# Will this change to a Trainium2 kernel pass its check?

The kernel runs 3 model parts in a row (glmedge, zamba, falcon3) on the 8 cores of one Trainium2 chip. It is written with Tile and Bass and kept as a source tree under src/, which a build step joins into one file. The check builds it, runs it in the instruction-level simulator with the race detector on, and compares the outputs with a reference. The source before the change passes.

## The change

~~~diff
--- a/src/glmedge/mlp.py
+++ b/src/glmedge/mlp.py
@@ -38,14 +38,14 @@
             k.tables.use(SILU_SET)
             pipe.piece(products, used, evacuate)
         yield 2 * HALF * len(halves) * EACH
-def turn_hidden(k, g, i, half):
-    if half == 0:
-        g.hid_t[i] = k.arena.tile(HID_T, [P, BLOCKS, P], BF16, "hid_t", i)
-    bank = k.arena.single("hid_t", BF16)[:].rearrange("p (n f) -> p n f", n=8)
-    turn(k.nc, k.consts, bank, [g.hid[i, half][:, m * P : m * P + P] for m in range(BLOCKS // 2)])
-    to = g.hid_t[i][:, half * BLOCKS // 2 : (half + 1) * BLOCKS // 2, :]
-    (k.nc.scalar.copy if half else k.nc.vector.tensor_copy)(to, bank[:, : BLOCKS // 2, :])
-    yield HALF
+def turn_hidden(k, g, i):
+    g.hid_t[i] = k.arena.tile(HID_T, [P, BLOCKS, P], BF16, "hid_t", i)
+    for half in range(2):
+        bank = k.arena.single("hid_t", BF16)[:].rearrange("p (n f) -> p n f", n=8)
+        turn(k.nc, k.consts, bank, [g.hid[i, half][:, m * P : m * P + P] for m in range(BLOCKS // 2)])
+        to = g.hid_t[i][:, half * BLOCKS // 2 : (half + 1) * BLOCKS // 2, :]
+        (k.nc.scalar.copy if half else k.nc.vector.tensor_copy)(to, bank[:, : BLOCKS // 2, :])
+        yield 500
 def down(k, g, i):
     pipe, hid_t = k.pipe, g.hid_t[i]
     partial = k.arena.tile(PARTIAL, [P, CORES, OWN + 2], BF16, "partial", i)
--- a/src/schedule.py
+++ b/src/schedule.py
@@ -52,20 +52,21 @@
     z.make_constants()
     f.make_constants()
     sides, keys_0 = [], Side(keys.turn_keys(k, f, 0), 8000)
+    k.stream.need("down")
     for i in range(3):
+        turned = Side(mlp.turn_hidden(k, g, i), 3000)
         if i < 2:
-            loom.weave(mlp.gate_up(k, g, i + 1, (0,)), keys_0, *sides)
+            loom.weave(mlp.gate_up(k, g, i + 1, (0,)), turned, keys_0, *sides)
         else:
             drain(keys_0)
             z.start()
             loom.until(lambda: 0 in z.row, *sides)
-            k.stream.need("states")
-            loom.weave(inproj.project_steps_and_states(k, z, 0), *sides)
-        k.stream.need("down")
-        loom.weave(mlp.turn_hidden(k, g, i, 0))
-        loom.weave(mlp.turn_hidden(k, g, i, 1))
+            k.stream.need("values")
+            loom.weave(inproj.project_steps_and_states(k, z, 0), turned, *sides)
+            loom.weave(inproj.project_values(k, z, 0, (0, 1)), turned, *sides)
+        loom.until(lambda: turned.done, turned, *sides)
         loom.weave(mlp.down(k, g, i), *sides)
-        sides.append(Side(finished(k, g, z, i), 3000 if i < 2 else 0))
+        sides.append(Side(finished(k, g, z, i)))
         if i < 2:
             loom.weave(mlp.gate_up(k, g, i + 1, (1,)), keys_0, *sides)
     return sides
@@ -94,11 +95,10 @@
         rest = sides + ends
         if i:
             loom.until(lambda: i in z.row, *rest)
-            loom.weave(inproj.project_steps_and_states(k, z, i), *filter(None, [before]), *rest)
+            loom.weave(inproj.project_steps_and_states(k, z, i), before, *rest)
         first = Side(chain.decays_and_links(k, z, i))
-        k.stream.need("values")
-        loom.weave(inproj.project_values(k, z, i, (0, 1)), *filter(None, [before]), first, *rest)
-        if before:
+        if i:
+            loom.weave(inproj.project_values(k, z, i, (0, 1)), before, first, *rest)
             loom.until(lambda: before.done, before, first, *rest)
             k.stream.need("out")
             loom.weave(out.project_out(k, z, i - 1), first, *rest)
~~~

## Review

The change moves turn_hidden, the stream.need calls and the value projection. In which order does src/schedule.py run the parts around the changed lines, and where do the stream.need calls stand?

~~~text
$ cat -n src/schedule.py | sed -n '1,80p'
1	from concourse import mybir
2	from src.common.weave import Side, drain
3	from src.falcon3 import chain as falcon3_chain, keys, rope as falcon3_rope
4	from src.falcon3.plan import Falcon3
5	from src.glmedge import attention, finish as glmedge_finish, mlp, prologue, qkv, wo
6	from src.glmedge.plan import Glmedge
7	from src.zamba import chain, finish as zamba_finish, inproj, out
8	from src.zamba.plan import Zamba
9	ENGINES = {getattr(mybir.EngineType, name) for name in ("PE", "Activation", "DVE", "Pool", "SP")}
10	def loads(k, g, z, f):
11	    g.load_first()
12	    g.load_rest()
13	    for layer in (g, z, f):
14	        layer.load_vectors()
15	def attention_part(k, g):
16	    loom, due = k.loom, k.exchange.due
17	    loom.weave(prologue.first_norm(k, g, 0))
18	    attend = []
19	    for i in range(3):
20	        norm = Side(prologue.first_norm(k, g, i + 1) if i < 2 else iter(()))
21	        loom.weave(qkv.project(k, g, i), norm, *attend)
22	        drain(norm)
23	        if i == 0:
24	            g.load_own()
25	            k.vectors.load()
26	        attend.append(Side(attention.attend(k, g, i)))
27	    loom.until(lambda: attend[1].done, *attend)
28	    loom.reach(due["a", 0], *attend)
29	    k.vectors.turn()
30	    loom.weave(wo.attention_out(k, g, 0), attend[2])
31	    norm = Side(wo.second_norm(k, g, 0))
32	    loom.until(lambda: norm.done, norm, attend[2])
33	    loom.reach(due["a", 1], attend[2])
34	    loom.weave(wo.attention_out(k, g, 1), attend[2])
35	    norm = Side(wo.second_norm(k, g, 1))
36	    loom.until(lambda: norm.done and attend[2].done, norm, attend[2])
37	    def last_tile():
38	        yield k.exchange.left(("a", 2))
39	        yield from wo.attention_out(k, g, 2, side=True)
40	        yield from wo.second_norm(k, g, 2)
41	        yield from mlp.factor(k, g, 2)
42	    return Side(last_tile())
43	def mlp_part(k, g, z, f, last):
44	    loom = k.loom
45	    first, second = Side(mlp.factor(k, g, 0)), Side(mlp.factor(k, g, 1))
46	    loom.until(lambda: first.done, first, last)
47	    k.stream.need("gate and up")
48	    loom.weave(mlp.gate_up(k, g, 0, (0, 1)), second, last)
49	    k.read_rank()
50	    z.load_weights()
51	    loom.until(lambda: last.done and second.done, second, last)
52	    z.make_constants()
53	    f.make_constants()
54	    sides, keys_0 = [], Side(keys.turn_keys(k, f, 0), 8000)
55	    for i in range(3):
56	        if i < 2:
57	            loom.weave(mlp.gate_up(k, g, i + 1, (0,)), keys_0, *sides)
58	        else:
59	            drain(keys_0)
60	            z.start()
61	            loom.until(lambda: 0 in z.row, *sides)
62	            k.stream.need("states")
63	            loom.weave(inproj.project_steps_and_states(k, z, 0), *sides)
64	        k.stream.need("down")
65	        loom.weave(mlp.turn_hidden(k, g, i, 0))
66	        loom.weave(mlp.turn_hidden(k, g, i, 1))
67	        loom.weave(mlp.down(k, g, i), *sides)
68	        sides.append(Side(finished(k, g, z, i), 3000 if i < 2 else 0))
69	        if i < 2:
70	            loom.weave(mlp.gate_up(k, g, i + 1, (1,)), keys_0, *sides)
71	    return sides
72	def finished(k, g, z, i):
73	    end = glmedge_finish.finish(k, g, i)
74	    while i not in g.x2:
75	        yield next(end)
76	    after = next(end, 0)
77	    yield k.exchange.left(("b", i)) + (8000, 9000, 5000)[i]
78	    yield from inproj.factors(k, z, i)
79	    if after:
80	        yield 1000
~~~

Lines 62 and 64 call stream.need for "states" and "down"; the change hoists "down" before the loop at line 55 and replaces "states" by "values". What does the remainder of src/schedule.py do with the sides?

~~~text
$ cat -n src/schedule.py | sed -n '80,123p'
80	        yield 1000
81	        yield from end
82	def zamba_part(k, g, z, f, sides):
83	    loom = k.loom
84	    turned = Side(keys.turn_keys(k, f, 1))
85	    ends, before = [turned], None
86	    def first_output():
87	        yield from zamba_finish.finish(k, z, 0, g.x2[0])
88	        yield 3000
89	        while not turned.done:
90	            yield 500
91	        falcon3_rope.spread_zero(k, f)
92	        yield from falcon3_chain.decode(k, f, z.x3[0])
93	    for i in range(3):
94	        rest = sides + ends
95	        if i:
96	            loom.until(lambda: i in z.row, *rest)
97	            loom.weave(inproj.project_steps_and_states(k, z, i), *filter(None, [before]), *rest)
98	        first = Side(chain.decays_and_links(k, z, i))
99	        k.stream.need("values")
100	        loom.weave(inproj.project_values(k, z, i, (0, 1)), *filter(None, [before]), first, *rest)
101	        if before:
102	            loom.until(lambda: before.done, before, first, *rest)
103	            k.stream.need("out")
104	            loom.weave(out.project_out(k, z, i - 1), first, *rest)
105	            ends.append(Side(first_output() if i == 1 else zamba_finish.finish(k, z, i - 1, g.x2[i - 1])))
106	            rest = sides + ends
107	        loom.weave(inproj.project_values(k, z, i, (2, 3)), first, *rest)
108	        before = Side(chain.values_and_mix(k, z, i))
109	        k.stream.need("gate")
110	        loom.weave(inproj.project_gate(k, z, i), first, before, *rest)
111	        loom.until(lambda: first.done, first, before, *rest)
112	    loom.until(lambda: before.done, before, *ends)
113	    loom.weave(out.project_out(k, z, 2), *ends)
114	    k.root.store()
115	    ends.append(Side(zamba_finish.finish(k, z, 2, g.x2[2])))
116	    loom.until(lambda: all(side.done for side in sides + ends), *sides, *ends)
117	def run(k):
118	    g, z, f = Glmedge(k), Zamba(k), Falcon3(k)
119	    with k.tc.manual_schedule(engines=ENGINES):
120	        loads(k, g, z, f)
121	        sides = mlp_part(k, g, z, f, attention_part(k, g))
122	        f.load_weights()
123	        zamba_part(k, g, z, f, sides)
~~~

The need calls moved by the change belong to the stream, src/common/stream.py. What does need issue, in which order, and what do the weight loads wait on?

~~~text
$ cat -n src/common/stream.py | sed -n '1,58p'
1	from collections import deque
2	from concourse import mybir
3	from src.common.arena import Place
4	from src.common.types import BF16, P
5	DEPTH, RUN = 16, 512
6	RATE = 190.0
7	BEHIND = mybir.DependencyInfo(mybir.DependencyClass.Sync, mybir.DependencyReason.DATA)
8	class Stream:
9	    def __init__(self, k):
10	        self.k, self.turn, self.queue = k, 0, deque()
11	        self.ring = [k.tc.alloc_semaphore(f"stream_{n}") for n in range(DEPTH)]
12	        self.mark = None
13	    def load(self, tile, *pieces, run=RUN):
14	        sem = self.ring[self.turn % DEPTH]
15	        self.turn += 1
16	        with self.k.tc.tile_critical(name=f"load_{self.turn}", done={(sem, 16 * len(pieces)): [tile]}) as section:
17	            for dst, src in pieces:
18	                self.k.nc.sync.dma_start(dst, src, max_dma_last_dim=run).then_inc(sem, 16)
19	        return section
20	    def add(self, label, tile, *pieces, run=RUN):
21	        self.queue.append((label, tile, pieces, run))
22	    def _next(self):
23	        _, tile, pieces, run = self.queue.popleft()
24	        section = self.load(tile, *pieces, run=run)
25	        if self.mark:
26	            self.k.tc.add_manual_dep(section, self.mark, BEHIND, reason="the stream follows PE")
27	        return sum(dst.nbytes() for dst, _ in pieces)
28	    def flow(self):
29	        while True:
30	            yield self._next() / RATE if self.queue else 500
31	    def need(self, label):
32	        while any(one[0] == label for one in self.queue):
33	            self._next()
34	class Weight:
35	    VIEWS = {"tile": "(n p) c -> p n c", "run": "(p n) c -> p n c", "pair": "(r p j) c -> p r j c"}
36	    def __init__(self, k, place, name, rows, columns, each, order="tile"):
37	        self.k, self.each, self.order, self.tiles = k, each, order, []
38	        for first in range(0, rows // P, each):
39	            at = Place(place.region, place.offset + first * columns * 2)
40	            self.tiles.append(k.arena.tile(at, [P, each, columns], BF16, f"{name}_{first}"))
41	    def loads(self, source):
42	        pairs = self.order == "pair"
43	        view = source.rearrange(self.VIEWS[self.order], p=P, **({"j": 2} if pairs else {}))
44	        step = self.each // 2 if pairs else self.each
45	        for i, tile in enumerate(self.tiles):
46	            to = tile[:].rearrange("p (r j) c -> p r j c", j=2) if pairs else tile[:]
47	            yield tile, (to, view[:, i * step : i * step + step])
48	    def add(self, label, source):
49	        for tile, piece in self.loads(source):
50	            self.k.stream.add(label, tile, piece)
51	    def __getitem__(self, at):
52	        n, columns = at if isinstance(at, tuple) else (at, slice(None))
53	        return self.tiles[n // self.each][:, n % self.each, columns]
54	    def tiles_of(self, first, last):
55	        return self.tiles[first // self.each : -(-last // self.each)]
56	def in_turn(*each):
57	    for loads in zip(*each):
58	        yield from loads
~~~

stream.py line 3 imports from src/common/arena.py, from which hid_t and its PSUM bank are taken in the changed turn_hidden. How are tiles placed there, and what does single return?

~~~text
$ cat -n src/common/arena.py | sed -n '1,61p'
1	from typing import NamedTuple
2	from concourse.bass import MemoryType
3	from src.common.types import BF16, F32, P
4	REGIONS = {
5	    "gate_up": 49152,
6	    "down": 24576,
7	    "qkv": 16384,
8	    "wo": 8192,
9	    "zin": 37120,
10	    "ring_a": 3 * 4128,
11	    "ring_b": 3 * 4128,
12	    "small_x": 1024,
13	    "const": 4288,
14	    "resid": 6784,
15	    "partial": 2 * 4128,
16	    "temp_a": 9216,
17	    "temp_b": 23072,
18	}
19	BANK = 2048
20	class Place(NamedTuple):
21	    region: str
22	    offset: int
23	    size: int = 0
24	    copies: int = 1
25	    def at(self, i):
26	        return START[self.region] + self.offset + (i % self.copies) * self.size
27	def starts():
28	    at, out = 0, {}
29	    for name, size in REGIONS.items():
30	        assert size % 32 == 0, name
31	        out[name] = at
32	        at += size
33	    return out
34	START = starts()
35	class Arena:
36	    MAIN, SIDE, SINGLE = (0, 2), (4,), (6, 7)
37	    def __init__(self, tc, stack):
38	        self.sbuf = stack.enter_context(tc.sbuf_pool(name="arena", bufs=1))
39	        self.psum = stack.enter_context(tc.psum_pool(name="banks", bufs=1))
40	        self.turn = {self.MAIN: 0, self.SIDE: 0, self.SINGLE: 0}
41	    def tile(self, place, shape, dtype, name, i=0):
42	        width = 4 if dtype == F32 else 2
43	        for n in shape[1:]:
44	            width *= n
45	        end = place.offset + (place.size * place.copies if place.size else width)
46	        assert end <= REGIONS[place.region] and (not place.size or width <= place.size), (name, end, width)
47	        return self.sbuf.tile(list(shape), dtype, name=f"{name}_{i}", offset=place.at(i))
48	    def _banks(self, name, slots, size, dtype):
49	        self.turn[slots] += 1
50	        at = slots[(self.turn[slots] - 1) % len(slots)] * BANK
51	        return self.psum.tile([P, size // (4 if dtype == F32 else 2)], dtype, name=name, offset=at)
52	    def pair(self, name):
53	        self.turn[self.MAIN] += 1
54	        at = self.MAIN[(self.turn[self.MAIN] - 1) % len(self.MAIN)]
55	        return [self.psum.tile([P, 512], F32, name=f"{name}_{n}", offset=(at + n) * BANK) for n in range(2)]
56	    def main(self, n, name):
57	        return self.psum.tile([P, 512], F32, name=name, offset=n * BANK)
58	    def wide(self, name):
59	        return self._banks(name, self.SIDE, 2 * BANK, F32)
60	    def single(self, name, dtype=F32):
61	        return self._banks(name, self.SINGLE, BANK, dtype)
~~~

src/common/weave.py is imported by src/schedule.py at line 2. How do Side, drain and the loom choose which generator emits next?

~~~text
$ cat -n src/common/weave.py | sed -n '1,33p'
1	COLUMNS_PER_NS = 1.5
2	class Side:
3	    def __init__(self, steps, wait=0):
4	        self.steps, self.wait, self.done = steps, wait, False
5	    def pass_time(self, ns):
6	        self.wait -= ns
7	        while not self.done and self.wait <= 0:
8	            wait = next(self.steps, None)
9	            self.done, self.wait = wait is None, wait or 0
10	    def drain(self):
11	        for _ in self.steps:
12	            pass
13	        self.done = True
14	def drain(*sides):
15	    for side in sides:
16	        side.drain()
17	class Loom:
18	    def __init__(self):
19	        self.clock, self.stream = 0, None
20	    def _pass_time(self, ns, sides):
21	        self.clock += ns
22	        for side in sides:
23	            side.pass_time(ns)
24	    def weave(self, main, *sides):
25	        for columns in main:
26	            ns = columns / COLUMNS_PER_NS
27	            self._pass_time(ns, sides)
28	            self.stream.pass_time(ns)
29	    def until(self, ready, *sides):
30	        while not ready():
31	            self._pass_time(250, sides)
32	    def reach(self, time, *sides):
33	        self.until(lambda: self.clock >= time, *sides)
~~~

The arena places each SBUF tile at Place.at(i), modulo copies, and single alternates PSUM banks 6 and 7 (lines 26, 36, 61); Side.pass_time runs steps as emitted columns pass. What do the other parts of mlp.py read of hid, hid_t and the PSUM banks?

~~~text
$ cat -n src/glmedge/mlp.py | sed -n '1,59p'
1	from src.common.exchange import sums
2	from src.common.norms import rstd_of_parts
3	from src.common.residual import PARTIAL
4	from src.common.tables import SILU as SILU_SET
5	from src.common.transposes import turn
6	from src.common.types import ACT, ALU, BF16, CORES, KT, OWN, P, TILES, WIDTH
7	from src.glmedge.config import EPS, HIDDEN
8	from src.glmedge.plan import FACTORS, HID, HID_T, SILU
9	HALF, BLOCKS = HIDDEN // 2, HIDDEN // P
10	EACH = 4
11	def factor(k, g, i):
12	    yield k.exchange.left(("b", i))
13	    g.factor[i] = g.stat(i, place=FACTORS)
14	    rstd_of_parts(k, g.factor[i][:], sums(k.exchange.b[i][:]), WIDTH, EPS)
15	def gate_up(k, g, i, halves):
16	    nc, pipe, factor = k.nc, k.pipe, g.factor[i]
17	    banks = {half: [k.arena.main(2 * half + n, "gate_up") for n in range(2)] for half in halves}
18	    silu = {half: k.arena.tile(SILU, [P, HALF], BF16, "silu", half) for half in halves}
19	    for half in halves:
20	        g.hid[i, half] = k.arena.tile(HID, [P, HALF], BF16, "hid", 2 * i + half)
21	    def evacuate():
22	        for count, half in enumerate(halves, 1):
23	            gate, up = banks[half]
24	            pipe.act(lambda: nc.scalar.activation(silu[half][:], gate[:, :HALF], ACT.Silu, scale=factor[:]))
25	            out = g.hid[i, half][:]
26	            pipe.dve(lambda: nc.vector.scalar_tensor_tensor(out, up[:, :HALF], factor[:], silu[half][:], ALU.mult, ALU.mult), after_act=count)
27	        finished = [factor, *(t for half in halves for t in (*banks[half], silu[half], g.hid[i, half]))]
28	        return {(pipe.by_act, len(halves)): [], (pipe.by_dve, len(halves)): finished}
29	    for first in range(0, KT, EACH):
30	        products = [
31	            (bank[:, :HALF], k.exchange.operand(i, n), w[n, slice(half * HALF, half * HALF + HALF)], n == 0, n == KT - 1)
32	            for n in range(first, first + EACH) for half in halves for bank, w in zip(banks[half], (g.gate, g.up))
33	        ]
34	        used = [k.exchange.b[i], *(t for w in (g.gate, g.up) for t in w.tiles_of(first, first + EACH))]
35	        if first + EACH < KT:
36	            pipe.piece(products, used + [bank for half in halves for bank in banks[half]])
37	        else:
38	            k.tables.use(SILU_SET)
39	            pipe.piece(products, used, evacuate)
40	        yield 2 * HALF * len(halves) * EACH
41	def turn_hidden(k, g, i, half):
42	    if half == 0:
43	        g.hid_t[i] = k.arena.tile(HID_T, [P, BLOCKS, P], BF16, "hid_t", i)
44	    bank = k.arena.single("hid_t", BF16)[:].rearrange("p (n f) -> p n f", n=8)
45	    turn(k.nc, k.consts, bank, [g.hid[i, half][:, m * P : m * P + P] for m in range(BLOCKS // 2)])
46	    to = g.hid_t[i][:, half * BLOCKS // 2 : (half + 1) * BLOCKS // 2, :]
47	    (k.nc.scalar.copy if half else k.nc.vector.tensor_copy)(to, bank[:, : BLOCKS // 2, :])
48	    yield HALF
49	def down(k, g, i):
50	    pipe, hid_t = k.pipe, g.hid_t[i]
51	    partial = k.arena.tile(PARTIAL, [P, CORES, OWN + 2], BF16, "partial", i)
52	    for c in range(4):
53	        bank = k.arena.main(2 + c % 2 if c < 2 or i == TILES - 1 else c % 2, "down")
54	        out = partial[:, 2 * c : 2 * c + 2, :OWN]
55	        products = [(bank[:], hid_t[:, m, :], g.down[m, slice(512 * c, 512 * c + 512)], m == 0, m == BLOCKS - 1) for m in range(BLOCKS)]
56	        evacuate = lambda: pipe.copy_out(c % 2, out, bank[:].rearrange("p (s c) -> p s c", s=2), [bank, partial])
57	        pipe.piece(products, [hid_t, *g.down.tiles], evacuate)
58	        yield 512 * BLOCKS
59	    k.exchange.scatter(("a", i), k.exchange.a[i][:, :, :OWN], partial[:, :, :OWN])
~~~

The arena places hid_t by a constant HID_T that arena.py does not define. Where does src/glmedge/plan.py place HID_T and the other glmedge tiles, and with how many copies?

~~~text
$ cat -n src/glmedge/plan.py | sed -n '1,63p'
1	from concourse import bass
2	from src.common.arena import Place
3	from src.common.stream import Weight, in_turn
4	from src.common.types import BF16, F32, KT, OWN, P, TILES, WIDTH
5	from src.glmedge.config import HIDDEN, NAME
6	WQ, WK, WV = Place("qkv", 0), Place("qkv", 8192), Place("qkv", 12288)
7	WO, GATE, UP, DOWN = Place("wo", 0), Place("gate_up", 0), Place("gate_up", 24576), Place("down", 0)
8	X, X_OWN = Place("down", 0, 4096, TILES), Place("zin", 32768)
9	COS, SIN, GAIN, GAIN_RAW = (Place("const", at) for at in (3456, 3648, 3840, 3904))
10	STATS, FACTORS = Place("temp_b", 14080, 32, 16), Place("const", 4064, 32, TILES)
11	QK, TURNED_QK, BY_COS, BY_SIN = (Place("temp_b", at) for at in (0, 1536, 2304, 3072))
12	V, K_T, Q_T = Place("temp_b", 3840, 256, TILES), Place("temp_b", 4608), Place("temp_b", 5376, 512, 2)
13	PROBS, PROBS_T, MIXED = Place("temp_b", 6400, 1536, 2), Place("temp_b", 9472, 1536, 2), Place("temp_b", 12544, 512, TILES)
14	SILU, HID, HID_T = Place("temp_a", 0, 768, 2), Place("temp_a", 1536, 768, 4), Place("temp_a", 4608, 1536, 2)
15	AT_ONCE = 16
16	class Glmedge:
17	    def __init__(self, k):
18	        self.k, self.w = k, k.of(NAME)
19	        tile = k.arena.tile
20	        self.x = [tile(X, [P, WIDTH], BF16, "x", i) for i in range(TILES)]
21	        self.x_own = tile(X_OWN, [P, TILES, OWN], BF16, "x_own")
22	        self.wq, self.wk, self.wv = (Weight(k, at, name, WIDTH, n, 8, "run") for at, name, n in ((WQ, "wq", 256), (WK, "wk", P), (WV, "wv", P)))
23	        self.wo = Weight(k, WO, "wo", WIDTH, OWN, 8)
24	        self.gate, self.up = (Weight(k, at, name, WIDTH, HIDDEN, 2, "pair") for at, name in ((GATE, "gate"), (UP, "up")))
25	        self.down = Weight(k, DOWN, "down", HIDDEN, WIDTH, 1)
26	        self.cos, self.sin = tile(COS, [P, TILES, 32], BF16, "cos"), tile(SIN, [P, TILES, 32], BF16, "sin")
27	        self.k_t = tile(K_T, [P, TILES * P], BF16, "k_t")
28	        self.v, self.x1, self.factor, self.qk, self.hid, self.hid_t = {}, {}, {}, {}, {}, {}
29	        self.rounded, self.x2 = {}, {}
30	    def stat(self, n, width=1, place=STATS):
31	        return self.k.arena.tile(place, [P, width], F32, "stat", n)
32	    def load_first(self):
33	        k, w = self.k, self.w
34	        load = lambda *args: k.stream.load(*args, run=4096)
35	        load(self.x[0], (self.x[0][:], w["x"][:P, :]))
36	        raw = k.arena.tile(GAIN_RAW, [P, KT], BF16, "gain_raw")
37	        self.gain = k.arena.tile(GAIN, [P, KT], F32, "gain")
38	        load(raw, (raw[:], w["g_a"].rearrange("(p n) -> p n", p=P)))
39	        k.nc.vector.tensor_copy(self.gain[:], raw[:])
40	        first, second = zip(*(tuple(weight.loads(w[name])) for weight, name in ((self.wq, "w_q"), (self.wk, "w_k"), (self.wv, "w_v"))))
41	        for tile, piece in first:
42	            load(tile, piece)
43	        load(self.x[1], (self.x[1][:], w["x"][P : 2 * P, :]))
44	        for tile, piece in second:
45	            load(tile, piece)
46	        for tile, name in ((self.cos, "cos"), (self.sin, "sin")):
47	            load(tile, (tile[:], w[name].rearrange("(i p) c -> p i c", p=P)))
48	        load(self.x[2], (self.x[2][:], w["x"][2 * P :, :]))
49	    def load_vectors(self):
50	        self.k.vectors.pair("g_m", self.w["g_m"])
51	    def load_own(self):
52	        own = self.w["x"][:, bass.ds(self.k.early_rank * OWN, OWN)].rearrange("(i p) c -> p i c", p=P)
53	        self.k.nc.gpsimd.dma_start(self.x_own[:], own)
54	    def load_rest(self):
55	        k, w = self.k, self.w
56	        for tile, piece in self.wo.loads(w["w_o"]):
57	            k.stream.load(tile, piece)
58	        for n, (tile, piece) in enumerate(in_turn(self.gate.loads(w["w_gate"]), self.up.loads(w["w_up"]))):
59	            if n < AT_ONCE:
60	                k.stream.load(tile, piece)
61	            else:
62	                k.stream.add("gate and up", tile, piece)
63	        self.down.add("down", w["w_down"])
~~~

The arena regions gate_up, down, zin, temp_a and temp_b are shared across layers. Where does src/zamba/plan.py place its weights and temporaries, and which labels enter the stream and in which order?

~~~text
$ cat -n src/zamba/plan.py | sed -n '1,78p'
1	from concourse import bass
2	from src.common.arena import Place
3	from src.common.stream import Weight
4	from src.common.types import ALU, BF16, F32, KT, P, TILES, TOKENS, WIDTH
5	from src.zamba.config import ALL_CHANNELS, CHANNELS, GROUPS, HEADS, NAME, STATE, TAPS
6	WZ, WVAL, WBC, WDT, WO = Place("zin", 0), Place("zin", 16384), Place("zin", 32768), Place("zin", 36864), Place("qkv", 0)
7	SKIP = Place("const", 3936)
8	U, INTER, TAPS_D, SKIP_D = (Place("temp_b", at) for at in (0, 3872, 14592, 19712))
9	VAL_T, GATED = Place("temp_b", 4896), Place("temp_b", 4896)
10	PUT, GET = Place("temp_b", 5920, 256, TILES), Place("temp_b", 6688)
11	VAL_DT, MIX_T, DECAYED = Place("temp_b", 6944), Place("temp_b", 6944), Place("temp_b", 7968, 1024, 2)
12	STEPS, FADE, CROSS = Place("temp_b", 10016), Place("temp_b", 10016), Place("temp_b", 12064)
13	FACTOR_ROW, DIAGONAL, DECAYS = Place("temp_b", 12832, 512, 2), Place("temp_b", 13856), Place("temp_b", 14368)
14	SILU_Z, SMALL, STATS = Place("temp_b", 20736, 1024, 2), Place("temp_b", 22784, 32, 5), Place("temp_b", 14464, 32, 4)
15	TILES_U = CHANNELS // P + 1
16	class Zamba:
17	    def __init__(self, k):
18	        self.k, self.w = k, k.of(NAME)
19	        self.put, self.get, self.decayed, self.factor, self.silu_z, self.dt, self.log = {}, {}, {}, {}, {}, {}, {}
20	        self.fade, self.decays, self.cross, self.row, self.steps, self.u_bank, self.val_t, self.gated, self.mix_t = {}, {}, {}, {}, {}, {}, {}, {}, {}
21	        self.x3 = {}
22	    def small(self, n, name, dtype=F32):
23	        return self.k.arena.tile(SMALL, [P, HEADS], dtype, name, n)
24	    def stat(self, n):
25	        return self.k.arena.tile(STATS, [P, 1], F32, "zstat", n)
26	    def parts(self, rank):
27	        group = rank // 2 * STATE
28	        starts = (rank * CHANNELS, ALL_CHANNELS + group, ALL_CHANNELS + GROUPS * STATE + group)
29	        return [bass.ds(start, width) for start, width in zip(starts, (CHANNELS, STATE, STATE))]
30	    def load_vectors(self):
31	        w, v = self.w, self.k.vectors
32	        v.pair("g_a_zamba", w["g_a"])
33	        v.column("g_o", w["g_o"].rearrange("(n c) -> n c", c=P))
34	        def rows(view):
35	            values, put, get = (w["taps"][:, columns] for columns in self.parts(self.k.early_rank))
36	            for m in range(TILES_U - 1):
37	                yield view[TAPS * m : TAPS * m + TAPS, :], values[:, m * P : m * P + P]
38	            yield view[TAPS * m + TAPS :, :STATE], put
39	            yield view[TAPS * m + TAPS :, STATE:], get
40	        v.columns("taps", TAPS * TILES_U, rows)
41	        for name in ("dt_bias", "a_log", "skip"):
42	            v.spread(name, w[name][:])
43	    def make_constants(self):
44	        k, nc, v = self.k, self.k.nc, self.k.vectors
45	        self.bias, self.rate = v.on_all("dt_bias"), v.on_all("a_log")
46	        k.tables.exp(self.rate, self.rate)
47	        nc.vector.tensor_scalar_mul(self.rate, self.rate, -1.0)
48	        skip = k.arena.tile(SKIP, [P, CHANNELS // P], F32, "skip")
49	        for half in range(2):
50	            rows = slice(half * STATE, half * STATE + STATE)
51	            nc.vector.tensor_copy(skip[rows, :], v.on_all("skip")[rows, half::2])
52	        self.skip_d = self._diagonals(SKIP_D, skip[:], "skip_d")
53	        self.taps_d = self._diagonals(TAPS_D, v["taps"], "taps_d")
54	    def start(self):
55	        self.u = self.k.arena.tile(U, [P, TILES_U, TAPS - 1 + TOKENS], BF16, "u")
56	        self.k.nc.vector.memset(self.u[:, :, : TAPS - 1], 0.0)
57	    def _diagonals(self, place, columns, name):
58	        n = columns.shape[1]
59	        out = self.k.arena.tile(place, [P, n, P], BF16, name)
60	        ident = self.k.consts.ident[:].unsqueeze(1).to_broadcast([P, n, P])
61	        self.k.nc.gpsimd.tensor_tensor(out[:], ident, columns.unsqueeze(2).to_broadcast([P, n, P]), ALU.mult)
62	        return out
63	    def load_weights(self):
64	        k, w, add = self.k, self.w, self.k.stream.add
65	        self.wz, self.wval = (Weight(k, at, name, WIDTH, CHANNELS, 2, "pair") for at, name in ((WZ, "wz"), (WVAL, "wval")))
66	        self.wdt = k.arena.tile(WDT, [P, KT, HEADS], BF16, "wdt")
67	        self.wbc = k.arena.tile(WBC, [P, KT, 2 * STATE], BF16, "wbc")
68	        values, put, get = (w["w_u"][:, columns] for columns in self.parts(k.rank))
69	        rows, tiles = "(r p j) c -> p r j c", "p (r j) c -> p r j c"
70	        both = ((put, slice(0, STATE)), (get, slice(STATE, 2 * STATE)))
71	        by_j = lambda t, order, j: t.rearrange(order, j=2, **({"p": P} if order == rows else {}))[:, :, j]
72	        add("states", self.wdt, *((by_j(self.wdt[:], tiles, j), by_j(w["w_dt"], rows, j)) for j in range(2)))
73	        add("states", self.wbc, *((by_j(self.wbc[:, :, at], tiles, j), by_j(source, rows, j)) for source, at in both for j in range(2)))
74	        for tile, (dst, src) in self.wval.loads(values):
75	            add("values", tile, *((dst[:, :, j], src[:, :, j]) for j in range(2)))
76	        self.wz.add("gate", w["w_z"])
77	        self.wo = Weight(k, WO, "zwo", CHANNELS, WIDTH, 1)
78	        self.wo.add("out", w["w_o"])
~~~

The changed loop calls inproj.project_steps_and_states and, newly, inproj.project_values before mlp.down. What do these generators read, write and set in src/zamba/inproj.py?

~~~text
$ cat -n src/zamba/inproj.py | sed -n '1,53p'
1	from src.common.exchange import sums
2	from src.common.norms import rstd_of_parts
3	from src.common.types import ALU, BF16, F32, KT, P, WIDTH
4	from src.zamba.config import CHANNELS, EPS, HEADS, TAPS
5	from src.zamba.plan import DIAGONAL, FACTOR_ROW, SILU_Z, TILES_U
6	def factors(k, z, i):
7	    nc = k.nc
8	    factor = z.factor[i] = z.stat(i)
9	    rstd_of_parts(k, factor[:], sums(k.exchange.b[i][:]), WIDTH, EPS)
10	    diagonal = k.arena.tile(DIAGONAL, [P, 2, P], BF16, "diagonal", i)
11	    nc.vector.tensor_scalar_mul(diagonal[:, 0, :], k.consts.ident[:], factor[:])
12	    nc.vector.scalar_tensor_tensor(diagonal[:, 1, :], k.consts.ident[:], factor[:], diagonal[:, 0, :], ALU.mult, ALU.subtract)
13	    yield 1500
14	    bank = k.arena.single("factor_row")
15	    for part in range(2):
16	        nc.tensor.matmul(bank[:, :P], k.consts.ones[:], diagonal[:, part, :], start=part == 0, stop=part == 1)
17	    z.row[i] = k.arena.tile(FACTOR_ROW, [P, P], F32, "factor_row", i)
18	    nc.scalar.copy(z.row[i][:], bank[:, :P])
19	def to_tokens(k, z, i, row, tiles):
20	    count = tiles.stop - tiles.start
21	    raw = z.u_bank[i][tiles.start // (TILES_U - 1)][:, : count * P].rearrange("p (m f) -> p m f", m=count)
22	    out = z.u[:, tiles, TAPS - 1 + i * P : TAPS - 1 + i * P + P]
23	    k.nc.vector.tensor_tensor(out, raw, row[:].unsqueeze(1).to_broadcast([P, count, P]), ALU.mult)
24	def project_steps_and_states(k, z, i):
25	    nc = k.nc
26	    z.u_bank[i] = [k.arena.main(n, f"u{n}") for n in range(2)]
27	    bank = z.u_bank[i][1]
28	    z.steps[i] = bank[:, P : P + HEADS]
29	    for n in range(KT):
30	        k.stream.mark = nc.tensor.matmul(z.steps[i], k.exchange.operand(i, n), z.wdt[:, n, :], start=n == 0, stop=n == KT - 1).ins.name
31	        yield 50
32	    for n in range(KT):
33	        k.stream.mark = nc.tensor.matmul(bank[:, :P], z.wbc[:, n, :], k.exchange.operand(i, n), start=n == 0, stop=n == KT - 1).ins.name
34	        yield P
35	    to_tokens(k, z, i, z.row[i], slice(TILES_U - 1, TILES_U))
36	def project_values(k, z, i, tiles):
37	    bank = z.u_bank[i][0]
38	    for m in tiles:
39	        for n in range(KT):
40	            w = z.wval[n, m * P : m * P + P]
41	            to = bank[:, m * P : m * P + P]
42	            k.stream.mark = k.nc.tensor.matmul(to, w, k.exchange.operand(i, n), start=n == 0, stop=n == KT - 1).ins.name
43	            yield P
44	    if m == TILES_U - 2:
45	        to_tokens(k, z, i, z.row[i], slice(0, TILES_U - 1))
46	def project_gate(k, z, i):
47	    bank = k.arena.main(2, "z")
48	    for n in range(KT):
49	        to = bank[:, :CHANNELS]
50	        k.stream.mark = k.nc.tensor.matmul(to, k.exchange.operand(i, n), z.wz[n], start=n == 0, stop=n == KT - 1).ins.name
51	        yield CHANNELS
52	    z.silu_z[i] = k.arena.tile(SILU_Z, [P, CHANNELS], BF16, "silu_z", i)
53	    k.tables.silu(z.silu_z[i][:], bank[:, :CHANNELS], scale=z.factor[i][:])
~~~

The hazards: stream.need for "down" and "values" earlier over DOWN/X and zin bytes; HID and HID_T slots; PSUM banks 0 to 3 and 6, 7 with u_bank held during down. The chain sides in src/schedule.py lines 98 and 108 now get fewer woven columns before the second starts, since "first" is no longer woven with tiles (0, 1) at i = 0. What does src/zamba/chain.py emit in decays_and_links and values_and_mix?

~~~text
$ cat -n src/zamba/chain.py | sed -n '1,26p'
1	from src.zamba.conv import convolve_states, convolve_values
2	from src.zamba.decay import fades, step_sizes
3	from src.zamba.link import links
4	from src.zamba.mix import mix, values_by_token
5	from src.zamba.out import turn_gated
6	def decays_and_links(k, z, i):
7	    while i and i - 1 not in z.gated:
8	        yield 300
9	    steps = step_sizes(k, z, i)
10	    yield 4500
11	    fades(k, z, i, steps)
12	    yield 1000
13	    convolve_states(k, z, i)
14	    yield 2500
15	    links(k, z, i)
16	def values_and_mix(k, z, i):
17	    yield 1200
18	    convolve_values(k, z, i)
19	    yield 1500
20	    with_dt = values_by_token(k, z, i)
21	    yield 1200
22	    while i not in z.silu_z:
23	        yield 300
24	    mix(k, z, i, with_dt)
25	    yield 2000
26	    turn_gated(k, z, i)
~~~

At i = 0 convolve_values can now be emitted before fades and convolve_states, and the emission order of values_by_token and links may change. STEPS and FADE are both placed at temp_b 10016 and VAL_T and GATED at 4896 (src/zamba/plan.py lines 9 and 12). Which tiles do the functions of src/zamba/mix.py read and place, including VAL_DT, GATED and INTER?

~~~text
$ cat -n src/zamba/mix.py | sed -n '1,37p'
1	from src.common.transposes import turn
2	from src.common.types import ALU, BF16, P, TILES
3	from src.zamba.config import CHANNELS, HEAD, HEADS
4	from src.zamba.plan import DECAYED, GATED, INTER, TILES_U, VAL_DT
5	def scaled(k, out, values, factors, on=None):
6	    by_head = lambda v: v.rearrange("p (h e) -> p h e", h=HEADS)
7	    (on or k.nc.vector).tensor_tensor(by_head(out), by_head(values), factors.unsqueeze(2).to_broadcast([P, HEADS, HEAD]), ALU.mult)
8	def values_by_token(k, z, i):
9	    bank = k.arena.single("val", BF16)
10	    turn(k.nc, k.consts, bank[:].rearrange("p (n f) -> p n f", n=8), [z.val_t[i][:, m, :] for m in range(TILES_U - 1)])
11	    with_dt = k.arena.tile(VAL_DT, [P, CHANNELS], BF16, "val_dt", i)
12	    scaled(k, with_dt[:], bank[:, :CHANNELS], z.dt[i][:])
13	    return with_dt
14	def mix(k, z, i, with_dt):
15	    nc = k.nc
16	    both = k.arena.wide("mix")
17	    own, before = both[:, :CHANNELS], both[:, 512:]
18	    for m in range(TILES_U - 1):
19	        nc.tensor.matmul(own[:, m * P : m * P + P], z.val_t[i][:, m, :], z.skip_d[:, m, :], start=m == 0, stop=False, skip_group_check=True)
20	    for h in range(HEADS):
21	        at = slice(h * HEAD, h * HEAD + HEAD)
22	        nc.tensor.matmul(own[:, at], z.fade[i][:, h, :], with_dt[:, at], start=False, stop=h == HEADS - 1, skip_group_check=True)
23	    gated = z.gated[i] = k.arena.tile(GATED, [P, CHANNELS], BF16, "gated", i)
24	    if i:
25	        for j in range(i):
26	            nc.tensor.matmul(before, z.cross[i][:, j, :], z.decayed[j][:], start=j == 0, stop=j == i - 1)
27	        inter = k.arena.tile(INTER, [P, CHANNELS], BF16, "inter", i)
28	        scaled(k, inter[:], before, z.decays[i][:, 1, :])
29	        nc.vector.tensor_tensor(inter[:], own, inter[:], ALU.add)
30	        nc.vector.tensor_tensor(gated[:], inter[:], z.silu_z[i][:], ALU.mult)
31	    else:
32	        nc.vector.tensor_tensor(gated[:], own, z.silu_z[i][:], ALU.mult)
33	    if i < TILES - 1:
34	        for j in range(i):
35	            scaled(k, z.decayed[j][:], z.decayed[j][:], z.decays[i][:, 2, :], on=nc.gpsimd)
36	        z.decayed[i] = k.arena.tile(DECAYED, [P, CHANNELS], BF16, "decayed", i)
37	        scaled(k, z.decayed[i][:], with_dt[:], z.decays[i][:, 0, :], on=nc.gpsimd)
~~~

links is the last step of the first chain side (src/zamba/chain.py line 15). What does src/zamba/link.py read of put, get and fade, and which place does it write?

~~~text
$ cat -n src/zamba/link.py | sed -n '1,13p'
1	from src.common.types import ALU, BF16, P
2	from src.zamba.config import HEADS
3	from src.zamba.plan import CROSS
4	def links(k, z, i):
5	    nc = k.nc
6	    bank = k.arena.single("cross")[:].rearrange("p (j f) -> p j f", j=4)
7	    for j in range(i + 1):
8	        nc.tensor.matmul(bank[:, j, :], z.put[j][:], z.get[i][:], start=True, stop=True)
9	    cross = z.cross[i] = k.arena.tile(CROSS, [P, 3, P], BF16, "cross", i)
10	    nc.vector.tensor_tensor(cross[:, i, :], bank[:, i, :], k.consts.upto[:], ALU.mult)
11	    if i:
12	        nc.vector.tensor_copy(cross[:, :i, :], bank[:, :i, :])
13	    nc.vector.tensor_tensor(z.fade[i][:], z.fade[i][:], cross[:, i, :].unsqueeze(1).to_broadcast([P, HEADS, P]), ALU.mult)
~~~

link.py line 13 scales fade, and mix.py line 22 reads it, so links must precede mix.

## Verdict

1. The change weaves turn_hidden between pieces of gate_up, hoists need("down"), projects values (0, 1) of tile 0 before down(2), and starts finished without 3000.
2. HID has four slots: gate_up(i + 1) half 0 writes slot 2 or 0, while turned reads 0, 1 or 2, 3. Tile waits for hid through by_dve. until(turned.done) precedes down.
3. Banks: u_bank of tile 0 stays in 0 and 1; down(2) takes 2 and 3 (mlp.py 53). turn_hidden fills and empties its bank 6 or 7 before yielding.
4. Loads: the queue order is down, states, values, so need("values") also issues any states still queued. X and x_own likely have their last use before the loop. Marks name earlier PE work.
5. Heaviest: at i = 0 the first chain side loses the columns of values (0, 1), so convolve_values precedes fades. VAL_T 4896 to 5920 and VAL_DT 6944 to 7968 miss PUT, GET, STEPS and CROSS. mix waits for silu_z, set when project_gate ends.
6. Open, low weight: wo.py and exchange internals were not read. It passes.

Forecast: passes.

## The check

~~~text
tile_stack_glmedge_zamba_falcon3.py: 48 modules, 1550 lines
Relative error of output 0 in the simulator: 4.297e-03
Relative error of output 1 in the simulator: 6.472e-03
Relative error of output 2 in the simulator: 7.220e-03
1 passed
~~~

## What the pass rests on

The check passed with relative errors up to 7.220e-03, so the forecast held. The change now writes value columns of tile 0 into bank 0 before down(2), and reads that bank after it. Does taking bank 3 and bank 0, in place of 3 and 2, for the last two pieces of down(2) make the kernel fail?

The guard is the bank choice in mlp.down line 53, which keeps down(2) in banks 2 and 3. The change writes tiles (0, 1) of project_values into bank 0 before down(2), while tiles (2, 3) and to_tokens use that bank after it. If piece c = 2 of down(2) takes bank 0, its first write has to wait for the last use of u0, the read by to_tokens on the vector engine; that read follows the matmuls of tiles (2, 3), which are traced behind the piece on PE. Tile's scheduler should find that cycle at the build. Before the change u0 was already placed in bank 0 there, but none of its value columns had been written.

~~~diff
--- a/src/glmedge/mlp.py
+++ b/src/glmedge/mlp.py
@@ -50,7 +50,7 @@
     pipe, hid_t = k.pipe, g.hid_t[i]
     partial = k.arena.tile(PARTIAL, [P, CORES, OWN + 2], BF16, "partial", i)
     for c in range(4):
-        bank = k.arena.main(2 + c % 2 if c < 2 or i == TILES - 1 else c % 2, "down")
+        bank = k.arena.main(2 + c % 2 if c < 2 or (i == TILES - 1 and c % 2) else c % 2, "down")
         out = partial[:, 2 * c : 2 * c + 2, :OWN]
         products = [(bank[:], hid_t[:, m, :], g.down[m, slice(512 * c, 512 * c + 512)], m == 0, m == BLOCKS - 1) for m in range(BLOCKS)]
         evacuate = lambda: pipe.copy_out(c % 2, out, bank[:].rearrange("p (s c) -> p s c", s=2), [bank, partial])
~~~

Likely a deadlock at the build, from Tile's scheduler: the down piece should wait for the release of tile u0 in bank 0, whose later matmuls stand behind that piece on PE. The 8 cores should never run.

~~~text
tile_stack_glmedge_zamba_falcon3.py: 48 modules, 1550 lines
E   concourse.bass_interp.DeadlockException: Deadlock detected!
E   Tile down_1666 (needed by I-4415, InstRemoteWaitInc from src/common/pipeline.py:8) is waiting for a slot of tag 'offset=0 bytes=2048 bufs=1 align_bytes=32' of pool 'banks' (bufs=1); all of that tag's slots are held by u0_1543.
E   If the tiles on a line above must be live at the same time, raise bufs= for their tag or give some of them another tag.
E   If tiles on the same bytes must be live at the same time, give one of them other bytes, for example with offset= or a larger ring window.
Core 0 deadlocked waiting for tile slot down_1666 (space=PSUM, bytes=262144, tag=Some("offset=0 bytes=2048 bufs=1 align_bytes=32_banks_98")) in I-4415
(cores stuck: [0]; every core's waits and its program are in check.log)
1 failed
~~~

## Why

The changed kernel passed. In src/schedule.py it projects value tiles (0, 1) of tile 0 into u0, in PSUM bank 0, before mlp.down(2); the matmuls of tiles (2, 3) and the to_tokens read on the vector engine use u0 after it. The bank choice in src/glmedge/mlp.py keeps down(2) in banks 2 and 3. With piece c = 2 moved to bank 0, Tile's scheduler stopped the build: down_1666 waited for a slot held by u0_1543. That run tests the bank choice alone, on the changed kernel; the HID slots, the stream loads and the order of links before mix were not isolated. To carry away: with tile 0's u_bank in banks 0 and 1, down(2) in banks 2 and 3 held before and after the change, and a piece in bank 0 between u0's earlier and later matmuls failed.

Read before the verdict: src/schedule.py:1-80, src/schedule.py:80-123, src/common/stream.py:1-58, src/common/arena.py:1-61, src/common/weave.py:1-33, src/glmedge/mlp.py:1-59, src/glmedge/plan.py:1-63, src/zamba/plan.py:1-78, src/zamba/inproj.py:1-53, src/zamba/chain.py:1-26, src/zamba/mix.py:1-37, src/zamba/link.py:1-13.
